# Will this change to a Trainium2 kernel pass its check?

The kernel runs 3 model parts in a row (granite350, mixerl, yuan) on the 8 cores of one Trainium2 chip. It is written with Tile and Bass and kept as a source tree under src/, which a build step joins into one file. The check builds it, runs it in the instruction-level simulator with the race detector on, and compares the outputs with a reference. The source before the change passes.

## The change

~~~diff
--- a/src/granite350/mixout.py
+++ b/src/granite350/mixout.py
@@ -32,12 +32,11 @@
         if e == 0:
             warm.keep(S, nc, k, 5, 5)
             c.turn_rows(S, nc, ar.bank(3))
-            fold.products(S, nc, k, 2)
-            warm.keep(S, nc, k, 5, 14)
+            fold.start(S, nc, k)
+            warm.keep(S, nc, k, 5, 20)
     for n in range(2):
         half = slice(512 * n, 512 * n + 512)
         S.dve.mark(nc.vector.scalar_tensor_tensor(m.x1[:, half], ar.bank(n), C.RESIDUAL, m.x[:, half], op0=ALU.mult, op1=ALU.add))
-    fold.bias(S, nc, k, 2)
     S.act.wait(S.dve, rows[1])
     norms.square_sum(S, nc, m.junk[:], m.x1b[:], k.ss2)
     S.act.wait(S.dve, ready[0])
--- a/src/granite350/order.py
+++ b/src/granite350/order.py
@@ -20,7 +20,7 @@
     for out, src in ((g.kall, g.kr), (g.vall, g.v)):
         ex.send(out[:], src[:], **rows_to_all)
     k.stream.batch("w_q1", sent=(g.kr,))
-    k.stream.batch("w_o1", *gains[1:], rows, *own, "w_down1", sent=(g.v,))
+    k.stream.batch("w_o1", *gains[1:], rows, *own, "m_up", sent=(g.v,))
     with k.beats.section("granite_own") as S:
         attention.run(S, nc, k)
         mixout.run(S, nc, k)
@@ -30,13 +30,14 @@
     ex.pair((g.xr[1][:], g.xs[1][:]), (g.fr[:], g.fo[:]))
     k.stream.batch("m_down", sent=(*g.xs, g.fo))
     def came():
-        mixer_fold.scale(S, nc, k)
+        fold.diagonals(S, nc, k, range(11, 16))
         S.pool.wait(S.dve, S.dve.n)
         blank(S, nc, k.y.y0, *k.y.y2[1:], k.m.y1[1])
     with k.beats.section("granite_early") as S:
         mlp.early(S, nc, k, came, lambda: fold.run(S, nc, k, (0, 1)))
     ex.pair((g.got[mlp.rows(mlp.EARLY, True), :], g.part[mlp.rows(mlp.EARLY, False), :]))
     with k.beats.section("granite_late_gate") as S:
+        mixer_fold.products(S, nc, k, 4)
+        mixer_fold.scale(S, nc, k)
         mlp.late_gate(S, nc, k)
-        fold.diagonals(S, nc, k, range(11, 16))
 
--- a/src/mixerl/fold.py
+++ b/src/mixerl/fold.py
@@ -1,21 +1,23 @@
-from src.common.types import ALU
+from src.common.types import ACT, ALU
 def products(S, nc, k, bank):
     w = k.stream.tiles["m_up"]
-    S.pe.wait(S.dve, S.dve.mark(nc.vector.tensor_copy(k.b_c16[:], k.b_c)))
     out = k.arena.bank(bank)[:, 0:4]
     for n in range(4):
         for i in range(8):
             last = nc.tensor.matmul(out[:, n : n + 1], lhsT=w[:, i, 128 * n : 128 * n + 128], rhs=k.b_c16[:, i : i + 1], start=i == 0, stop=i == 7)
     k.folded = S.pe.mark(last)
-    S.leave(S.pe, w, k.b_c16)
+    S.leave(S.pe, w, k.b_c16, k.arena.pairs[bank // 2])
+def start(S, nc, k):
+    S.dve.mark(nc.vector.tensor_copy(k.b_c16[:], k.b_c))
+    S.leave(S.dve, k.b_c16)
 def bias(S, nc, k, bank):
-    S.dve.wait(S.pe, k.folded)
     S.dve.mark(nc.vector.tensor_tensor(k.m.b_up[:], k.arena.bank(bank)[:, 0:4], k.b_up, op=ALU.add))
-    S.leave(S.dve, k.b_c16, k.m.b_up)
+    S.leave(S.dve, k.m.b_up, k.consts.cols, k.arena.pairs[bank // 2])
 def scale(S, nc, k):
     w = k.stream.tiles["m_up"]
+    S.act.wait(S.pe, k.folded)
     for i in range(8):
-        last = nc.vector.tensor_scalar(w[:, i, :], w[:, i, :], k.g_c[:, i : i + 1], None, op0=ALU.mult)
-    S.dve.mark(last)
-    S.leave(S.dve, w, k.consts.cols)
+        last = nc.scalar.activation(w[:, i, :], w[:, i, :], ACT.Copy, scale=k.g_c[:, i : i + 1])
+    S.act.mark(last)
+    S.leave(S.act, w, k.consts.cols)
 
--- a/src/mixerl/order.py
+++ b/src/mixerl/order.py
@@ -1,7 +1,7 @@
 from src.common import warm
 from src.granite350 import mlp
 from src.granite350.config import EARLY
-from src.mixerl import channels, hand, output, tokens
+from src.mixerl import channels, fold, hand, output, tokens
 from src.results import blank
 from src.mixerl import config as C
 from src.yuan import fold as yuan_fold
@@ -14,6 +14,7 @@
     ex.send(m.ht[:], m.hn[0:EARLY, :], **own)
     ex.send(m.xt[:], g.y0[0:EARLY, :], **own)
     with section("granite_late_up") as S:
+        fold.bias(S, nc, k, 4)
         mlp.late_up(S, nc, k)
         S.pool.mark(nc.gpsimd.tensor_copy(k.consts.ident32[:], k.consts.ident[:]))
         S.leave(S.pool, k.consts.ident, k.consts.ident32)
--- a/src/setup.py
+++ b/src/setup.py
@@ -30,8 +30,8 @@
     k.ss1, k.r1, k.ss2, k.r2 = (k.g.small[:, i : i + 1] for i in range(4))
     k.stream = Stream(ar, tc)
     granite_plan.loads(k.stream, k.w)
+    granite_plan.loads_down(k.stream, k.w)
     mixer_plan.loads(k.stream, mw, "m_up")
-    granite_plan.loads_down(k.stream, k.w)
     yuan_plan.loads_in(k.stream, yw, ((0, 0, 0), (0, 0, 1)))
     mixer_plan.loads(k.stream, mw, "m_tok")
     mixer_plan.loads(k.stream, mw, "m_down")
--- a/src/yuan/plan.py
+++ b/src/yuan/plan.py
@@ -29,7 +29,7 @@
         rows = w[("w_gate", "w_up")[q]].rearrange("(h p i) n -> h p i n", h=2, i=8)[h]
         stream.add(f"y_in{q}{g}{h}", [128, 4, C.OWN], [(rows[:, 4 * g : 4 * g + 4, :], lambda t: t[:])])
 def loads_down(stream, w):
-    for i, slot in ((0, 11), (2, 12), (1, 10)):
+    for i, slot in ((0, 10), (2, 11), (1, 12)):
         parts = []
         for q in range(2):
             a, n = C.HID[2 * i + q]
~~~

## Review

The change moves products, bias and scale of the mixer fold, and fold.diagonals, between sections, and reorders the weight loads. What order and what placement does setup.py give to the tiles and the stream?

~~~text
$ cat -n src/setup.py | sed -n '1,60p'
1	from types import SimpleNamespace
2	from src.common.arena import CONST, RECV, Arena, Region
3	from src.common.consts import Consts
4	from src.common.exchange import Exchange
5	from src.common.section import Beats
6	from src.common.stream import Stream
7	from src.common.types import BF
8	from src.granite350 import config as granite_config
9	from src.granite350 import plan as granite_plan
10	from src.mixerl import plan as mixer_plan
11	from src.yuan import plan as yuan_plan
12	def build(tc, ins, stack):
13	    nc = tc.nc
14	    k = SimpleNamespace(nc=nc)
15	    k.arena = ar = Arena(nc, stack)
16	    k.w = {n.removeprefix("granite350_"): v for n, v in ins.items() if n.startswith("granite350_")}
17	    mw = {n.removeprefix("mixerl_"): v for n, v in ins.items() if n.startswith("mixerl_")}
18	    yw = {n.removeprefix("yuan_"): v for n, v in ins.items() if n.startswith("yuan_")}
19	    k.g, k.m, k.y = granite_plan.tensors(ar), mixer_plan.tensors(ar), yuan_plan.tensors(ar)
20	    region = Region(ar, CONST, RECV)
21	    k.consts = c = Consts(region, granite_config.BIG)
22	    k.cos, k.sin = region("cos", [128, 32], BF, 2), region("sin", [128, 32], BF, 2)
23	    k.g_t, k.b_t, k.b_dn = (region(n, [128, 128], BF, 2) for n in ("g_t", "b_t", "b_dn"))
24	    k.b_c16 = region("b_c16", [128, 8], BF, 2)
25	    k.rows = {"g_t": (k.g_t, mw["g_t0"]), "b_t": (k.b_t, mw["b_t0"]), "b_dn": (k.b_dn, mw["b_c0down"])}
26	    k.g_a, k.g_m = (c.gain(k.w[n], granite_plan.ORDER) for n in ("g_a", "g_m"))
27	    k.g_c, k.b_c = (c.gain(mw[n], "(p k) -> p k") for n in ("g_c0", "b_c0"))
28	    k.g_y = [c.gain(yw["g_m"][1024 * h : 1024 * h + 1024], "(p k) -> p k") for h in range(2)]
29	    k.b_tu, k.b_td, k.b_up = (c.turned(v) for v in (mw["b_tu0"], mw["b_td0"], mw["b_c0up"]))
30	    k.ss1, k.r1, k.ss2, k.r2 = (k.g.small[:, i : i + 1] for i in range(4))
31	    k.stream = Stream(ar, tc)
32	    granite_plan.loads(k.stream, k.w)
33	    mixer_plan.loads(k.stream, mw, "m_up")
34	    granite_plan.loads_down(k.stream, k.w)
35	    yuan_plan.loads_in(k.stream, yw, ((0, 0, 0), (0, 0, 1)))
36	    mixer_plan.loads(k.stream, mw, "m_tok")
37	    mixer_plan.loads(k.stream, mw, "m_down")
38	    yuan_plan.loads_in(k.stream, yw, ((0, 1, 0), (0, 1, 1), *((1, g, h) for g in range(2) for h in range(2))))
39	    yuan_plan.loads_down(k.stream, yw)
40	    k.beats = Beats(tc)
41	    k.sems = {n: tc.alloc_semaphore(f"in_{n}") for n in ("x", "cos", "sin", "gains", "late", "last", "rows", *k.rows)}
42	    g, m, y = k.g, k.m, k.y
43	    buffers = [g.kall, g.vall, *g.xr, g.fr, g.got, m.xt, m.ht, *m.x2full, *m.got, *m.y1, *y.got, y.y0, *y.y2]
44	    stack.enter_context(tc.manual_schedule())
45	    k.ex = Exchange(tc, stack, buffers, 26)
46	    return k
~~~

Stream and Arena lie in src/common. How does stream.batch order the loads, and which slots do they take?

~~~text
$ cat -n src/common/stream.py | sed -n '1,60p'
1	from src.common.arena import SLOT, SLOTS
2	from src.common.types import BF
3	RINGS = 16
4	class Stream:
5	    def __init__(self, arena, tc):
6	        self.tc, self.nc, self.arena, self.n, self.batches = tc, tc.nc, arena, 0, 0
7	        self.sems = [tc.alloc_semaphore(f"ring{i}") for i in range(RINGS)]
8	        self.plan, self.tiles = [], {}
9	    def add(self, name, shape, parts, slot=None):
10	        self.plan.append((name, shape, parts, len(self.plan) % SLOTS if slot is None else slot))
11	    def batch(self, *items, sent=()):
12	        self.batches += 1
13	        done = {}
14	        with self.tc.tile_critical(name=f"stream{self.batches}", done=done):
15	            if sent:
16	                self.nc.sync.clobber_nop([self.nc.sync.lower_ap(b[:]) for b in sent])
17	            for item in items:
18	                for eng, tile, sem, copies in self._upto(item) if isinstance(item, str) else [item]:
19	                    for out, src in copies:
20	                        eng.dma_start(out=out, in_=src).then_inc(sem, 16)
21	                    done.setdefault((sem, 16 * len(copies)), []).extend([tile[:], *(b[:] for b in sent)])
22	                    sent = ()
23	    def place(self, name):
24	        _, shape, parts, slot = next(each for each in self.plan if each[0] == name)
25	        if name not in self.tiles:
26	            self.tiles[name] = self.arena.place(name, shape, BF, SLOT * slot)
27	        return self.tiles[name]
28	    def _upto(self, last):
29	        name = None
30	        while name != last:
31	            name, shape, parts, slot = self.plan[self.n]
32	            tile = self.place(name)
33	            yield self.nc.sync, tile, self.sems[self.n % RINGS], [(part(tile), src) for src, part in parts]
34	            self.n += 1
~~~

The stream gives a load without an explicit slot its position in the plan modulo SLOTS, and a semaphore by load index modulo 16, so the swap in setup.py moves m_up and the granite down weights. What are the exact granite adds in order?

~~~text
$ cat -n src/granite350/plan.py | sed -n '1,70p'
1	from types import SimpleNamespace
2	from src.common.arena import RECV
3	from src.common.types import BF, F32
4	ORDER = "(h p k) -> p h k"
5	def tensors(ar):
6	    def at(cell, name, shape, dtype=BF, at=0):
7	        return ar.cell(cell, "g_" + name, shape, dtype, at)
8	    return SimpleNamespace(
9	        x=at("x", "x", [128, 1024]),
10	        y0=at("y0", "y0", [128, 1024]),
11	        hT=at("hT", "hT", [128, 8, 128]),
12	        rope_a=at("rope_a", "rope_a", [128, 1024], F32),
13	        rope_b=at("rope_b", "rope_b", [128, 1024], F32),
14	        kr=at("kr", "kr", [128, 256]),
15	        v=at("v", "v", [128, 256]),
16	        qr=at("qr", "qr", [128, 1024]),
17	        vx=at("vx", "vx", [128, 8, 4, 65]),
18	        kT=at("kT", "kT", [128, 4, 8, 128]),
19	        kTp=ar.place("g_kTp", [128, 4, 6, 128], BF, RECV + 36928),
20	        qT=at("qT", "qT", [128, 4, 8, 4, 16]),
21	        p=[at("p", f"p{i}", [128, 512], at=1024 * i) for i in range(4)],
22	        mixT=at("mixT", "mixT", [128, 2, 4, 128]),
23	        mixN=at("mixN", "mixN", [128, 2, 4, 2, 64]),
24	        small=at("small", "small", [128, 64], F32),
25	        mrow=at("small", "mrow", [128, 16], at=256),
26	        junk0=at("mixT", "junk0", [128, 1024]),
27	        x1=at("rope_a", "x1", [128, 1024], F32),
28	        hidT=at("rope_b", "hidT", [128, 4, 4, 128]),
29	        x1b=at("qr", "x1b", [128, 1024]),
30	        xs=[at(cell, f"xs{e}", [128, 8, 64]) for e, cell in enumerate(("xo", "part"))],
31	        xr=[ar.place(f"g_xr{e}", [128, 8, 64], BF, RECV + 28736 + 1024 * e) for e in range(2)],
32	        xT=[at("hT", "xT0", [128, 8, 128]), at("qT", "xT1", [128, 8, 128], at=2048)],
33	        got=ar.place("g_got", [128, 1024], BF, RECV),
34	        fr=ar.place("g_fr", [128, 1], F32, RECV + 30784),
35	        fo=at("small2", "fo", [128, 1], F32, 448),
36	        sg=[at("p", f"sg{i}", [128, 512], F32, 2048 * i) for i in range(2)],
37	        hid=[at("mixN", f"hid{i}", [128, 512], at=1024 * i) for i in range(2)],
38	        junk=at("qT", "junk", [128, 1024]),
39	        part=at("xs", "part", [128, 1024]),
40	        kall=ar.place("g_kall", [128, 8, 256], BF, RECV),
41	        vall=ar.place("g_vall", [128, 8, 256], BF, RECV + 4096),
42	    )
43	def tile(x, t):
44	    return x.rearrange("p (h c k) -> p h k c", h=2, k=4)[:, t // 4, t % 4, :]
45	def loads(stream, w):
46	    def rows(name, h, cols=slice(0, 1024)):
47	        return w[name].rearrange("(h p k) n -> p h k n", h=2, k=4)[:, h, :, cols]
48	    def narrow(name):
49	        part = (w[name].rearrange("(h p k) n -> p h (k n)", h=2, k=4), lambda t: t[:].rearrange("p (h k) n -> p h (k n)", h=2))
50	        stream.add(name, [128, 8, 256], [part])
51	    def queries(n):
52	        parts = [(rows("w_q", h, slice(512 * n, 512 * n + 512)), lambda t, h=h: t[:, 4 * h : 4 * h + 4, :]) for h in range(2)]
53	        stream.add(f"w_q{n}", [128, 8, 512], parts)
54	    narrow("w_k")
55	    queries(0)
56	    narrow("w_v")
57	    queries(1)
58	    wo = w["w_o"].rearrange("(kp kv g e) n -> kp kv e g n", kp=2, kv=2, g=4)
59	    for kp in range(2):
60	        stream.add(f"w_o{kp}", [128, 4, 1024], [(wo[kp, kv], lambda t, kv=kv: t[64 * kv : 64 * kv + 64]) for kv in range(2)])
61	    for name in ("w_gate", "w_up"):
62	        for h in range(2):
63	            stream.add(f"{name}{h}", [128, 4, 1024], [(rows(name, h), lambda t: t[:])])
64	def loads_down(stream, w):
65	    down = w["w_down"].rearrange("(f p k) n -> f p k n", f=2, k=4)
66	    for f in range(2):
67	        stream.add(f"w_down{f}", [128, 4, 1024], [(down[f], lambda t: t[:])])
~~~

The granite adds are w_k, w_q0, w_v, w_q1, w_o0, w_o1, then the gate and up halves, ten in all, so slots 10 to 12 hold m_up, w_down0, w_down1 before and w_down0, w_down1, m_up after. How does arena.py lay out the slot area and the cells?

~~~text
$ cat -n src/common/arena.py | sed -n '1,60p'
1	from src.common.types import F32, U8
2	SLOT, SLOTS = 8192, 13
3	RING, CONST, RECV, WORK = 0, 106496, 110592, 163328
4	END = 212832
5	CELLS = dict(
6	    x=2048, y0=2048, hT=2048, rope_a=4096, rope_b=4096, kr=512, v=512, qr=2048, vx=4160, kT=8192, qT=4096, p=4096,
7	    mixT=2048, mixN=2048, small=512, small2=512, xs=2080, xo=2080, part=2048,
8	)
9	class Arena:
10	    def __init__(self, nc, stack):
11	        self.nc = nc
12	        self.base = -(-nc.sbuf_base // 32) * 32
13	        stack.enter_context(nc.sbuf_tensor("arena", [128, END], U8))
14	        at, self.cells = WORK, {}
15	        for name, size in CELLS.items():
16	            self.cells[name] = (at, at + size)
17	            at += size
18	        assert at <= END, at
19	        self.pairs = [nc.alloc_psum_tensor(f"pair{i}", [128, 1024], F32) for i in range(4)]
20	    def place(self, name, shape, dtype, offset):
21	        return self.nc.alloc_sbuf_tensor_at(name, list(shape), dtype, offset=self.base + offset)
22	    def cell(self, cell, name, shape, dtype, at=0, wide=False):
23	        a, b = self.cells[cell]
24	        size = 4 if dtype == F32 else 2
25	        for d in shape[1:]:
26	            size *= d
27	        assert wide or a + at + size <= b, (name, at, size)
28	        return self.place(name, shape, dtype, a + at)
29	    def bank(self, i):
30	        return self.pairs[i // 2][:, 512 * (i % 2) : 512 * (i % 2) + 512]
31	class Region:
32	    def __init__(self, arena, start, end):
33	        self.arena, self.at, self.end = arena, start, end
34	    def __call__(self, name, shape, dtype, size):
35	        n = size
36	        for d in shape[1:]:
37	            n *= d
38	        t = self.arena.place(name, shape, dtype, self.at)
39	        self.at += -(-n // 32) * 32
40	        assert self.at <= self.end, (name, self.at, self.end)
41	        return t
~~~

The waits and marks of each line and the effect of leave bear on the order between engines. What do Line, Section and Beats do in section.py?

~~~text
$ cat -n src/common/section.py | sed -n '1,60p'
1	class Line:
2	    def __init__(self, eng, sem):
3	        self.eng, self.sem, self.n, self.met = eng, sem, 0, {}
4	    def mark(self, inst):
5	        inst.then_inc(self.sem, 1)
6	        self.n += 1
7	        return self.n
8	    def settle(self, inst):
9	        self.wait(self, self.mark(inst))
10	        return self.n
11	    def wait(self, line, n):
12	        if n > self.met.get(line, 0):
13	            self.eng.wait_ge(line.sem, n)
14	            self.met[line] = n
15	class Section:
16	    def __init__(self, tc, sems, name):
17	        self.tc, self.name, self.done = tc, name, {}
18	        nc = tc.nc
19	        self.pe, self.act, self.dve, self.pool = (Line(e, s) for e, s in zip((nc.tensor, nc.scalar, nc.vector, nc.gpsimd), sems))
20	    def __enter__(self):
21	        self.body = self.tc.tile_critical(name=self.name, done=self.done)
22	        self.body.__enter__()
23	        return self
24	    def __exit__(self, *exc):
25	        for line in (self.pe, self.act, self.dve, self.pool):
26	            if line.n:
27	                self.done.setdefault((line.sem, line.n), [])
28	        return self.body.__exit__(*exc)
29	    def leave(self, line, *tensors):
30	        if line.n:
31	            self.done.setdefault((line.sem, line.n), []).extend(t[:] for t in tensors)
32	class Beats:
33	    def __init__(self, tc):
34	        self.tc, self.k = tc, 0
35	        self.sets = [[tc.alloc_semaphore(f"{e}{i}") for e in ("pe", "act", "dve", "pool")] for i in range(2)]
36	    def section(self, name):
37	        self.k += 1
38	        return Section(self.tc, self.sets[self.k % 2], name)
~~~

Line.wait places a section's explicit waits, and leave lists tensors in done under the line's current value if that value is not 0. The early section runs came and the fold callback inside mlp.early. Where does mlp.py call came and which engines and banks does early use?

~~~text
$ cat -n src/granite350/mlp.py | sed -n '1,80p'
1	from src.common import transpose
2	from src.common.matmul import accumulate
3	from src.common.types import ACT, ALU, BF
4	from src.granite350 import config as C
5	EARLY, LATE = 0, 1
6	BANKS = dict(w_gate=(0, 1), w_up=(2, 3), flip=(4, 5), down=(6, 7))
7	def rows(e, own):
8	    a = 64 * (e if own else 1 - e)
9	    return slice(a, a + 64)
10	def factors(S, nc, k):
11	    small, fr = k.g.small, k.g.fr
12	    S.dve.settle(nc.vector.tensor_copy(small[:, 8:10], k.r2.broadcast_to((128, 2))))
13	    for e in (EARLY, LATE):
14	        last = nc.vector.tensor_copy(small[rows(e, False), 8 + e : 9 + e], fr[rows(e, False), :])
15	    k.factors_ready = S.dve.mark(last)
16	    S.leave(S.dve, fr, small)
17	def factor(k, e):
18	    return k.g.small[:, 8 + e : 9 + e]
19	def products(S, nc, k, e, name, ready=()):
20	    x, marks = k.g.xT[e], []
21	    for h in range(2):
22	        w = k.stream.tiles[f"{name}{h}"]
23	        if ready:
24	            S.pe.wait(S.dve, ready[h])
25	        for n in range(2):
26	            pairs = [(x[:, 4 * h + i, :], w[:, i, 512 * n : 512 * n + 512]) for i in range(4)]
27	            marks.append(accumulate(S, nc, k.arena.bank(BANKS[name][n]), pairs, first=h == 0, last=h == 1))
28	    S.leave(S.pe, x, *[k.stream.tiles[f"{name}{h}"] for h in range(2)], k.arena.pairs[BANKS[name][0] // 2])
29	    return marks[2:]
30	def gate(S, nc, k, e, marks):
31	    done = []
32	    for n in range(2):
33	        S.act.wait(S.pe, marks[n])
34	        done.append(S.act.mark(nc.scalar.activation(k.g.sg[n][:], k.arena.bank(BANKS["w_gate"][n]), ACT.Silu, scale=factor(k, e))))
35	    S.leave(S.act, k.g.small, *k.g.sg, k.arena.pairs[BANKS["w_gate"][0] // 2])
36	    return done
37	def up(S, nc, k, e, marks, gated):
38	    done = []
39	    for n in range(2):
40	        S.dve.wait(S.pe, marks[n])
41	        S.dve.wait(S.act, gated[n])
42	        bank = k.arena.bank(BANKS["w_up"][n])
43	        done.append(S.dve.mark(nc.vector.scalar_tensor_tensor(k.g.hid[n][:], bank, factor(k, e), k.g.sg[n][:], op0=ALU.mult, op1=ALU.mult)))
44	    return done
45	def flip(S, nc, k, e, n, ready, line, copy):
46	    m = k.g
47	    out = k.arena.bank(BANKS["flip"][n]).bitcast(BF)
48	    S.pe.wait(S.dve, ready)
49	    units = m.hid[n][:].rearrange("p (c i) -> p i c", i=4)
50	    t = transpose.blocks(S, nc, k.consts.ident, [out[:, 128 * i : 128 * i + 128] for i in range(4)], [units[:, i, :] for i in range(4)])
51	    line.wait(S.pe, t)
52	    return line, line.mark(copy(m.hidT[:, 2 * e + n].rearrange("p k t -> p (k t)"), out[:, 0:512]))
53	def down(S, nc, k, e, n, ready=((), ())):
54	    for f in range(2):
55	        w = k.stream.tiles[f"w_down{f}"]
56	        if ready[f]:
57	            S.pe.wait(*ready[f])
58	        pairs = [(k.g.hidT[:, 2 * e + f, i, :], w[:, i, 512 * n : 512 * n + 512]) for i in range(4)]
59	        mark = accumulate(S, nc, k.arena.bank(BANKS["down"][n]), pairs, first=f == 0, last=f == 1)
60	    return mark
61	def evacuate(S, nc, k, e, n, mark):
62	    m, half, bank = k.g, slice(512 * n, 512 * n + 512), k.arena.bank(BANKS["down"][n])
63	    own, other = rows(e, True), rows(e, False)
64	    S.act.wait(S.pe, mark)
65	    S.act.mark(nc.scalar.activation(m.part[other, half], bank[other, :], ACT.Copy, scale=C.RESIDUAL))
66	    S.dve.wait(S.pe, mark)
67	    S.dve.mark(nc.vector.scalar_tensor_tensor(m.x1[own, half], bank[own, :], C.RESIDUAL, m.x1[own, half], op0=ALU.mult, op1=ALU.add))
68	def early(S, nc, k, came, turned):
69	    m, ar = k.g, k.arena
70	    ready = [S.dve.mark(nc.vector.tensor_copy(m.xT[0][:, 4 * h : 4 * h + 4, 64:128], m.xr[0][:, 4 * h : 4 * h + 4, :])) for h in range(2)]
71	    came()
72	    factors(S, nc, k)
73	    S.act.mark(nc.scalar.copy(m.xT[1][:, :, 0:64], m.xr[1][:]))
74	    S.leave(S.act, m.xT[1], m.xr[1])
75	    marks = products(S, nc, k, EARLY, "w_gate", ready)
76	    S.act.wait(S.dve, k.factors_ready)
77	    gated = gate(S, nc, k, EARLY, marks)
78	    hid = up(S, nc, k, EARLY, products(S, nc, k, EARLY, "w_up"), gated)
79	    ready = [flip(S, nc, k, EARLY, n, hid[n], line, copy) for n, (line, copy) in enumerate(((S.act, nc.scalar.copy), (S.dve, nc.vector.tensor_copy)))]
80	    turned()
~~~

The effect of done and of tensors absent from it decides whether later sections wait. Where do the docs define tile_critical and its done argument?

~~~text
$ grep -rnE 'tile_critical|clobber_nop' docs
(library or docs, not printed)
~~~

The grep in docs pointed to 02-tile.md lines 118 to 180 on critical sections. Which waits does Tile add between sections, and what does the done list have to name?

~~~text
$ cat -n docs/trainium-docs/programming-models/02-tile.md | sed -n '116,186p'
(library or docs, not printed)
~~~

The docs page says that with done= Tile orders an instruction of the body after the preceding work on whatever tensors that instruction touches, and that it puts no waits between the instructions of one body. Within early and late_gate the order inside must therefore be explicit. What stands in mlp.py lines 80 onward, including late_gate, late_up and their leaves?

~~~text
$ cat -n src/granite350/mlp.py | sed -n '78,125p'
78	    hid = up(S, nc, k, EARLY, products(S, nc, k, EARLY, "w_up"), gated)
79	    ready = [flip(S, nc, k, EARLY, n, hid[n], line, copy) for n, (line, copy) in enumerate(((S.act, nc.scalar.copy), (S.dve, nc.vector.tensor_copy)))]
80	    turned()
81	    for n in range(2):
82	        evacuate(S, nc, k, EARLY, n, down(S, nc, k, EARLY, n, ready))
83	    S.leave(S.pe, m.hidT, *m.hid, k.consts.ident, *[k.stream.tiles[f"w_down{h}"] for h in range(2)], *ar.pairs)
84	    S.leave(S.dve, m.xT[0], m.xr[0], m.x1, m.hidT, *m.hid, *m.sg, m.small, *ar.pairs)
85	    S.leave(S.act, m.part, m.hidT, m.small, *ar.pairs)
86	def late_gate(S, nc, k):
87	    gate(S, nc, k, LATE, products(S, nc, k, LATE, "w_gate"))
88	def late_up(S, nc, k):
89	    m, ar = k.g, k.arena
90	    hid = up(S, nc, k, LATE, products(S, nc, k, LATE, "w_up"), (0, 0))
91	    for n in range(2):
92	        flip(S, nc, k, LATE, n, hid[n], S.act, nc.scalar.copy)
93	    S.leave(S.pe, *m.hid, k.consts.ident, ar.pairs[2])
94	    S.leave(S.dve, *m.hid, *m.sg, m.small, ar.pairs[1])
95	    S.leave(S.act, m.hidT, ar.pairs[2])
96	def late_down(S, nc, k):
97	    m, ar = k.g, k.arena
98	    for n in range(2):
99	        evacuate(S, nc, k, LATE, n, down(S, nc, k, LATE, n))
100	    S.leave(S.pe, m.hidT, *[k.stream.tiles[f"w_down{h}"] for h in range(2)], ar.pairs[3])
101	    S.leave(S.act, m.part, ar.pairs[3])
102	    S.leave(S.dve, m.x1, ar.pairs[3])
103	def output(S, nc, k, e):
104	    m, own = k.g, rows(e, True)
105	    k.y0_ready = []
106	    for n, (line, eng) in enumerate((((S.dve, nc.vector), (S.pool, nc.gpsimd))[e], (S.pool, nc.gpsimd))):
107	        half = slice(512 * n, 512 * n + 512)
108	        k.y0_ready.append((line, line.settle(eng.tensor_tensor(m.y0[own, half], m.got[own, half], m.x1[own, half], op=ALU.add))))
109	        S.leave(line, m.y0, m.got, m.x1)
~~~

Late_up's flip writes bank 4 after a DVE mark that follows the bias, so the bias read is ordered before it. What runs in mixerl/order.py between late_gate and granite_late_up?

~~~text
$ cat -n src/mixerl/order.py | sed -n '1,60p'
1	from src.common import warm
2	from src.granite350 import mlp
3	from src.granite350.config import EARLY
4	from src.mixerl import channels, hand, output, tokens
5	from src.results import blank
6	from src.mixerl import config as C
7	from src.yuan import fold as yuan_fold
8	def run(k):
9	    nc, g, m, ex, section = k.nc, k.g, k.m, k.ex, k.beats.section
10	    own = dict(rearrange="R (j i) (S f) -> S (i R) j f", sizes={"i": 16})
11	    with section("mixer_hand") as S:
12	        mlp.output(S, nc, k, mlp.EARLY)
13	        hand.run(S, nc, k)
14	    ex.send(m.ht[:], m.hn[0:EARLY, :], **own)
15	    ex.send(m.xt[:], g.y0[0:EARLY, :], **own)
16	    with section("granite_late_up") as S:
17	        mlp.late_up(S, nc, k)
18	        S.pool.mark(nc.gpsimd.tensor_copy(k.consts.ident32[:], k.consts.ident[:]))
19	        S.leave(S.pool, k.consts.ident, k.consts.ident32)
20	    k.stream.batch("y_in010", sent=(m.hn, g.y0))
21	    with section("mixer_tokens") as S:
22	        tokens.run(S, nc, k)
23	    for out, src in zip(m.x2full, m.x2b):
24	        ex.gather_rows(out, src)
25	    with section("granite_late_down") as S:
26	        mlp.late_down(S, nc, k)
27	    warm.waiting(k, 5, 20)
28	    k.stream.batch("y_in111", sent=m.x2b)
29	    with section("mixer_channels") as S:
30	        channels.first(S, nc, k)
31	    for j in C.FIRST:
32	        ex.scatter(m.got[j], m.part[j])
33	    with section("mixer_last") as S:
34	        channels.last(S, nc, k)
35	        blank(S, nc, k.y.y2[0])
36	        yuan_fold.add(S, nc, k, (2, 3))
37	    with section("mixer_output") as S:
38	        output.first(S, nc, k)
39	    ex.send(m.y1[0][:], m.y1o[0][:], repeat="R p t f -> S p t R f")
40	    ex.pair((g.got[mlp.rows(mlp.LATE, True), :], g.part[mlp.rows(mlp.LATE, False), :]))
41	    k.stream.batch("y_down1", sent=m.y1o[0:1])
42	    with section("mixer_down2") as S:
43	        channels.down(S, nc, k, 2)
44	    ex.scatter(m.got[2], m.part[2])
45	    with section("yuan_fold") as S:
46	        yuan_fold.run(S, nc, k, range(8, 11))
47	        yuan_fold.on_pe(S, nc, k, range(11, 16))
~~~

The mixer_hand section, with mlp.output and hand.run, stands between granite_late_gate and granite_late_up in mixerl/order.py lines 11 to 16. Which banks, pairs and tensors of hand.py does mixer_hand use before the bias reads bank 4?

~~~text
$ grep -rnE . src/mixerl/hand.py
1:from src.common import norms
2:from src.common.types import ACT
3:from src.granite350.config import EARLY
4:from src.mixerl import config as C
5:def run(S, nc, k):
6:    g, m = k.g, k.m
7:    nc.scalar.preload_act_table(ACT.Gelu_apprx_tanh)
8:    norms.exponent(S, nc, m.small)
9:    norms.layernorm(S, nc, m.hn[0:EARLY, :], g.y0[0:EARLY, :], m.small[0:EARLY, 0:16], C.EPS, norms.half(m.small)[0:EARLY, :], k.y0_ready)
10:    S.leave(S.dve, g.y0, m.hn, m.small)
11:    S.leave(S.pool, m.small)
~~~

hand.py has no PE instruction, no bank and no b_up write, so bank 4 holds the folded sums there. How does channels.py read m_up and b_up, and do its leaves cover both?

~~~text
$ cat -n src/mixerl/channels.py | sed -n '8,82p'
8	    stats = k.m.small[:, 16 * j : 16 * j + 2]
9	    came = S.dve.mark(nc.vector.bn_aggr(stats, k.m.x2full[j][:, :, 128:140].bitcast(F32)))
10	    S.pool.wait(S.dve, came)
11	    return came, norms.rsqrt(S, nc, stats[:, 1:2], stats[:, 1:2], 1.0, C.EPS, norms.half(k.m.small))
12	def norm(S, nc, k, j, powered):
13	    m = k.m
14	    S.dve.wait(S.pool, powered)
15	    return S.dve.mark(norms.apply(nc, m.hj[j][:].rearrange("p (c f) -> p c f", c=8), m.x2full[j][:, :, 0:128], m.small[:, 16 * j : 16 * j + 2]))
16	def turn(S, nc, k, j, normed):
17	    m, c = k.m, k.consts
18	    S.pe.wait(S.dve, normed)
19	    out = k.arena.bank(NORM_BANKS[j]).bitcast(BF)
20	    cols = m.hj[j][:].rearrange("p (q i) -> p i q", i=8)
21	    t = transpose.blocks(S, nc, c.ident, [out[:, 128 * i : 128 * i + 128] for i in range(8)], [cols[:, i, :] for i in range(8)])
22	    line, copy = ((S.act, nc.scalar.copy), (S.dve, nc.vector.tensor_copy))[j > 0]
23	    line.wait(S.pe, t)
24	    k.hT_ready[j] = (line, line.mark(copy(m.hT[:, :, 128 * j : 128 * j + 128], out.rearrange("p (i t) -> p i t", i=8))))
25	def up(S, nc, k, group):
26	    m, ar = k.m, k.arena
27	    w = k.stream.tiles["m_up"]
28	    for j in group:
29	        S.pe.wait(*k.hT_ready[j])
30	    cols = slice(128 * group[0], 128 * group[-1] + 128)
31	    k.gelu_done = []
32	    for n in range(4):
33	        out = ar.bank(n)[:, 0 : 128 * len(group)]
34	        t = accumulate(S, nc, out, [(w[:, i, 128 * n : 128 * n + 128], m.hT[:, i, cols]) for i in range(8)])
35	        S.act.wait(S.pe, t)
36	        k.gelu_done.append(S.act.mark(nc.scalar.activation(m.gc[:, n, cols], out, ACT.Gelu_apprx_tanh, bias=m.b_up[:, n : n + 1])))
37	def down(S, nc, k, j):
38	    m, ar = k.m, k.arena
39	    w = k.stream.tiles["m_down"]
40	    for mark in k.gelu_done:
41	        S.pe.wait(S.act, mark)
42	    for n in range(2):
43	        out = ar.bank(4 + 2 * (j % 2) + n)
44	        t = accumulate(S, nc, out, [(m.gc[:, q, 128 * j : 128 * j + 128], w[:, q, 512 * n : 512 * n + 512]) for q in range(4)])
45	        line, copy = ((S.act, nc.scalar.copy), (S.dve, nc.vector.tensor_copy))[n]
46	        line.wait(S.pe, t)
47	        line.mark(copy(m.part[j][:, 4 * n : 4 * n + 4, :], out.rearrange("p (c f) -> p c f", c=4)))
48	    S.leave(S.pe, m.gc, w, ar.pairs[2 + j % 2])
49	    S.leave(S.act, m.part[j], ar.pairs[2 + j % 2])
50	    S.leave(S.dve, m.part[j], ar.pairs[2 + j % 2])
51	def first(S, nc, k):
52	    m, c, ar = k.m, k.consts, k.arena
53	    k.hT_ready = {}
54	    for j in C.FIRST:
55	        came, power = factor(S, nc, k, j)
56	        S.pe.wait(S.dve, came)
57	        warm.keep(S, nc, k, 5, 10)
58	        turn(S, nc, k, j, norm(S, nc, k, j, power))
59	    scaled = yuan_fold.scale(S, nc, k, range(4, 8))
60	    normed = norm(S, nc, k, 2, factor(S, nc, k, 2)[1])
61	    S.dve.wait(S.act, scaled)
62	    yuan_fold.add(S, nc, k, range(4, 8))
63	    up(S, nc, k, C.FIRST)
64	    S.pe.wait(S.act, k.gelu_done[0])
65	    turn(S, nc, k, 2, normed)
66	    yuan_fold.scale(S, nc, k, (2, 3))
67	    for j in C.FIRST:
68	        down(S, nc, k, j)
69	    k.gelu_done = []
70	    S.leave(S.pe, m.hT, c.ident, c.zeros, k.stream.tiles["m_up"], *ar.pairs[0:2], *m.hj)
71	    S.leave(S.act, m.hT, m.gc, m.b_up, *ar.pairs[0:2])
72	    S.leave(S.dve, *m.x2full, m.hT, m.small, *ar.pairs[0:2], *m.hj)
73	    S.leave(S.pool, m.small)
74	def last(S, nc, k):
75	    m, ar = k.m, k.arena
76	    k.hT_ready = {j: (S.act, 0) for j in C.LAST}
77	    up(S, nc, k, C.LAST)
78	    k.gelu_done = []
79	    nc.scalar.preload_act_table(ACT.Silu)
80	    S.leave(S.pe, m.hT, m.gc, k.stream.tiles["m_up"], *ar.pairs[0:2])
81	    S.leave(S.act, m.gc, m.b_up, *ar.pairs[0:2])
~~~

channels.py reads b_up on ACT and m_up on PE in later sections, and leaves both. Does the changed kernel pass the check?

## Verdict

1. Slots: ten granite loads precede, so w_down0, w_down1, m_up take slots 10, 11, 12 instead of m_up 10, w_down0 11, w_down1 12. yuan/plan.py follows with the same replacements. channels.py 70 and 80 leave m_up before the y_down1 batch.
2. m_up: scale was on DVE in a later section than products. Both now share granite_late_gate; act.wait(folded) orders the overwrite. Channels waits for ACT through leave.
3. Bank 4: mlp.py 83 to 85 leaves all pairs after early's flips. hand.py has no PE work, so the sums survive until bias. late_up's flip on PE waits for hid[0], a DVE mark after bias (mlp.py 48), so the overwrite is ordered.
4. Bias lost its folded wait, but late_gate leaves pairs[2] on PE, so Tile adds one. b_c16 is likewise left by start.
5. Heaviest risk: bank 4 between sections; it is ordered. No cycle was found: PE in late_gate needs finished early work and a queued load.

Forecast: passes.

## The check

~~~text
tile_stack_granite350_mixerl_yuan.py: 42 modules, 1479 lines
Relative error of output 0 in the simulator: 1.542e-03
Relative error of output 1 in the simulator: 3.785e-03
Relative error of output 2 in the simulator: 4.881e-03
1 passed
~~~

## What the pass rests on

The changed kernel passed, as handed in. Products and scale now share granite_late_gate, where Tile puts no waits between the body's own instructions; the wait on folded stands between the PE reads and the ACT overwrite of m_up. Does the race detector report m_up once this wait alone is gone?

In mixerl/fold.py, S.act.wait(S.pe, k.folded) holds ACT until the last of the 32 matmuls of products has read the unscaled m_up; ACT then multiplies m_up in place by g_c. Both stand in the section granite_late_gate, so Tile adds no wait between them, and gate's later wait on PE follows the scale. Without it, ACT can overwrite m_up while PE still reads it: a data race from the detector, or, likely less so, a wrong b_up.

~~~diff
--- a/src/mixerl/fold.py
+++ b/src/mixerl/fold.py
@@ -15,7 +15,6 @@
     S.leave(S.dve, k.m.b_up, k.consts.cols, k.arena.pairs[bank // 2])
 def scale(S, nc, k):
     w = k.stream.tiles["m_up"]
-    S.act.wait(S.pe, k.folded)
     for i in range(8):
         last = nc.scalar.activation(w[:, i, :], w[:, i, :], ACT.Copy, scale=k.g_c[:, i : i + 1])
     S.act.mark(last)
~~~

The build should succeed and the simulator should stop with a RaceCondition on m_up, likely between the PE matmul reads of products and the ACT activation write of scale in granite_late_gate.

~~~text
tile_stack_granite350_mixerl_yuan.py: 42 modules, 1478 lines
E   concourse.bass_interp.WorkerRaceCondition: Worker process crashed during simulation: 3 (exit code 1), 4 (exit code 1), 7 (exit code 1), 8 (exit code 1)
E   Worker 3 raised bass_rust.RaceCondition: Single-core race (core 2)
E   WRITE(timed_kernel/m_up_475) without proper synchronization with prior op READ(timed_kernel/m_up_475) which is PE instruction #452, but this WRITE is only synchronized with PE instructions through #451.
E   Prior Instruction I-1703 :  PE Matmult wait:S[collective_2_88]>=16 out=[dt.float32@pair2_set:[[1024, 128], [1, 1]]] in=[dt.bfloat16@timed_kernel/b_c16_214_set:[[8, 128], [1, 1]], dt.bfloat16@timed_kernel/m_up_475_set:[[4096, 128], [1, 128]]] start_tensor_calc=True stop_tensor_calc=False tile_size=(128, 128) tile_position=(0, 0)  layer=timed_kernel
E   Current Instruction I-1735 : ACT Activation wait:S[ring12]>=16 out=[dt.bfloat16@timed_kernel/m_up_475_set:[[4096, 128], [1, 512]]] in=[dt.bfloat16@timed_kernel/m_up_475_set:[[4096, 128], [1, 512]], 0, dt.float32@timed_kernel/cols_208_set+16:[[64, 128], [1, 1]], 0] func=ActivationFunctionType.Copy  layer=timed_kernel
E   Prior READ AP: PhysicalAccessPattern(ap=[[4096, 128], [1, 128]], offset=0, dtype=dt.bfloat16, dynamic_ap_info=None, memref='timed_kernel/m_up_475', memsetref='timed_kernel/m_up_475_set', shape_register=None, bass_ap=None)
E   Current WRITE AP: PhysicalAccessPattern(ap=[[4096, 128], [1, 512]], offset=0, dtype=dt.bfloat16, dynamic_ap_info=None, memref='timed_kernel/m_up_475', memsetref='timed_kernel/m_up_475_set', shape_register=None, bass_ap=None)
E   Shadow view of prior READ:746
E   Shadow view of current WRITE:784
E   Prior Instruction Traceback:
E     File "test_sim_stack_granite350_mixerl_yuan.py", line 1161, in test_tile_stack_granite350_mixerl_yuan
E       _rtest()
E     File "test_sim_stack_granite350_mixerl_yuan.py", line 867, in test_tile_stack_granite350_mixerl_yuan
E       _ret = tile_stack_granite350_mixerl_yuan_kernel(tc, ins, outs)
E     File "src/main.py:11, in tile_stack_granite350_mixerl_yuan_kernel
E       schedule__run(tc, ins, outs)
E     File "src/schedule.py:9, in schedule__run
E       granite350_order__run(k)
E     File "src/granite350/order.py:40, in granite350_order__run
E       mixerl_fold__products(S, nc, k, 4)
E     File "src/mixerl/fold.py:7, in mixerl_fold__products
E       last = nc.tensor.matmul(out[:, n : n + 1], lhsT=w[:, i, 128 * n : 128 * n + 128], rhs=k.b_c16[:, i : i + 1], start=i == 0, stop=i == 7)
E   Current Instruction Traceback:
E     File "test_sim_stack_granite350_mixerl_yuan.py", line 1161, in test_tile_stack_granite350_mixerl_yuan
E       _rtest()
E     File "test_sim_stack_granite350_mixerl_yuan.py", line 867, in test_tile_stack_granite350_mixerl_yuan
E       _ret = tile_stack_granite350_mixerl_yuan_kernel(tc, ins, outs)
E     File "src/main.py:11, in tile_stack_granite350_mixerl_yuan_kernel
E       schedule__run(tc, ins, outs)
E     File "src/schedule.py:9, in schedule__run
E       granite350_order__run(k)
E     File "src/granite350/order.py:41, in granite350_order__run
E       mixerl_fold__scale(S, nc, k)
E     File "src/mixerl/fold.py:19, in mixerl_fold__scale
E       last = nc.scalar.activation(w[:, i, :], w[:, i, :], common_types__ACT.Copy, scale=k.g_c[:, i : i + 1])
E   caused by RuntimeError: in instruction I-1735: OpDebugInfo(OpDebugInfoData { op_name: None, tensorizer_id: None, filename: Some("tile_stack_granite350_mixerl_yuan.py"), lineno: Some(942), bass_funcname: Some("mixerl_fold__scale"), kernel_name: Some("test_tile_stack_granite350_mixerl_yuan:timed_kernel"), 
E   (The other workers' errors are in this exception's `raised`, and on stderr.)
1 failed
~~~

## Why

In src/mixerl/fold.py the changed products and scale both run in section granite_late_gate: PE reads the unscaled m_up, and ACT then multiplies it in place. S.act.wait(S.pe, k.folded) holds the overwrite until the last matmul of products. With that line alone removed, the run failed with a RaceCondition on core 2: the ACT write to m_up was synchronized with PE through instruction 451, while the matmul read was 452. The passing run does not isolate the other orders, such as slots 10 to 12, or bank 4 between products, bias and flip.

In these runs, the in-place scale of m_up held where the engine that scaled it had waited on k.folded beforehand, DVE in bias before the change and ACT in scale after it, and it raced where ACT's wait was gone.

Read before the verdict: src/setup.py:1-60, src/common/stream.py:1-60, src/granite350/plan.py:1-70, src/common/arena.py:1-60, src/common/section.py:1-60, src/granite350/mlp.py:1-80, docs/trainium-docs/programming-models/02-tile.md:116-186, src/granite350/mlp.py:78-125, src/mixerl/order.py:1-60, src/mixerl/channels.py:8-82.
